# Will this change to a Trainium2 kernel pass its check?

The kernel runs 3 model parts in a row (tinyllama, hgrn, minicpm2) on the 8 cores of one Trainium2 chip. It is written with Tile and Bass and kept as a source tree under src/, which a build step joins into one file. The check builds it, runs it in the instruction-level simulator with the race detector on, and compares the outputs with a reference. The source before the change passes.

## The change

~~~diff
--- a/src/hgrn/plan.py
+++ b/src/hgrn/plan.py
@@ -9,7 +9,7 @@
     Buf("h_w_o", (CT, 2 * CORES, OWN), BF16, "t_attend", "h_ffn"),
     *weights.bufs("h_w_gate", KT, HID, 1, "t_attend", "h_ffn1"),
     *weights.bufs("h_w_up", KT, HID, 1, "t_attend", "h_ffn1"),
-    *weights.bufs("h_w_down", CORES * len(HID_TILES), OWN, 1, "t_wave3", "h_close"),
+    *weights.bufs("h_w_down", CORES * len(HID_TILES), OWN, 1, "t_wave3", "m_mix"),
     Buf("h_half_bias", (CT, 2), F32, "start", "h_mix"),
     *each("h_sq0", (P, 2, T), BF16, "t_wave0", "h_mix"),
     *each("h_ss0", (1, 2, T), BF16, "t_wave0", "h_mix"),
@@ -18,7 +18,7 @@
     *[Buf(f"h_{name}{m}", (CT, 3 if name == "pre" else 1, WIDEST), F32, "h_project", "h_mix") for m in range(2) for name in SCRATCH],
     *[b for m in range(2) for b in each(f"h_trail{m}_", (CT, 1, T), F32, "h_project", "h_mix")],
     *each("h_mixT", (CT, 2, T), BF16, "h_project", "h_mix"),
-    *each("h_x1", (P, 2, T), F32, "h_mix", "h_close"),
+    *each("h_x1", (P, 2, T), F32, "h_mix", "m_mix"),
     *each("h_sq", (P, 2, T), BF16, "h_mix", "h_ffn"),
     *each("h_gx", (P, 2, T), BF16, "h_mix", "h_ffn1"),
     *each("h_ss", (1, 2, T), BF16, "h_mix", "h_ffn1"),
--- a/src/minicpm2/plan.py
+++ b/src/minicpm2/plan.py
@@ -5,14 +5,14 @@
 ROW = PAST + 1
 QKV = G * 2 * E + 2 * E + E
 PLAN = [
-    Buf("m_v_sb", (P, B, POS_TILES * E), BF16, "h_close", "m_attend"),
+    Buf("m_v_sb", (P, B, POS_TILES * E), BF16, "m_qkv", "m_attend"),
     Buf("m_kT", (P, PAIRS, ROW), BF16, "t_mix", "m_attend"),
     Buf("m_w_once", (P, KT, (G + 2) * E), BF16, "h_ffn", "h_ffn1"),
     Buf("m_w_qkv", (P, KT, QKV), BF16, "h_ffn1", "m_qkv"),
     Buf("m_w_o", (E, G, D), BF16, "h_ffn", "m_mix"),
-    *weights.bufs("m_w_gate", KT, HID, 1, "h_mix", "m_ffn"),
-    *weights.bufs("m_w_up", KT, HID, 1, "h_mix", "m_ffn"),
-    Buf("m_w_down", (P, HID_TILES, D), BF16, "h_close", "m_ffn"),
+    *weights.bufs("m_w_gate", KT, HID, 1, "m_qkv", "m_ffn"),
+    *weights.bufs("m_w_up", KT, HID, 1, "m_qkv", "m_ffn"),
+    Buf("m_w_down", (P, HID_TILES, D), BF16, "m_qkv", "m_ffn"),
     Buf("m_rot", (P, P), BF16, "start", "m_qkv"),
     Buf("m_pick", (P, E), BF16, "start", "m_mix"),
     Buf("m_spread", (B, HEADS), BF16, "start", "m_attend"),
--- a/src/schedule.py
+++ b/src/schedule.py
@@ -99,7 +99,7 @@
     h_enter.send_sums(kit, 1)
     mark, send_mix = project(kit, 1)
     send_mix()
-    push(m_ffn.loads(kit) + m_qkv.loads(kit) + m_oproj.loads(kit), after=mark)
+    push(m_qkv.loads(kit) + m_oproj.loads(kit), after=mark)
     for c in range(COUNT):
         h_oproj.run(kit, c)
     behind, ahead = (h_ffn.gate_up(kit, c) for c in range(COUNT))
@@ -124,7 +124,7 @@
     outputs.store_kept(kit, 0, kit.outs[0])
     tok = done.turn(1, kit.kept["h_y"][1])
     mark = m_qkv.run(kit)
-    kit.stream.push(m_cache.value_loads(kit) + m_ffn.down_loads(kit), after=mark)
+    kit.stream.push(m_cache.value_loads(kit) + m_ffn.loads(kit) + m_ffn.down_loads(kit), after=mark)
     done.store(1, tok, kit.outs[1], after=mark)
     m_attention.scores(kit)
     m_attention.mix(kit)
~~~

## Review

The diff moves the pushes of m_ffn.loads in src/schedule.py behind m_qkv.run and changes birth and death phases of buffers in two plan files. What is the order of phases and pushes around the two hunks of src/schedule.py?

~~~text
$ cat -n src/schedule.py | sed -n '66,145p'
66	    t_attention.mix(kit, 1)
67	    t_oproj.send(kit, 1)
68	    t_attention.mix(kit, 0)
69	    t_oproj.send(kit, 0)
70	    kit.vectors.finish()
71	    h_project.biases(kit)
72	    m_setup.matrices(kit)
73	    evac = Evac(kit.nc)
74	    m_cache.turn_keys(kit, evac, range(0, 6))
75	    for c in range(COUNT):
76	        t_oproj.run(kit, c)
77	    m_cache.turn_keys(kit, evac, range(6, 12))
78	    wave = t_ffn.gate_up(kit, 0).wave_steps(4)
79	    mark = wave[0]()
80	    push(loads[4:] + t_ffn.down_loads(kit) + h_project.loads(kit) + h_oproj.loads(kit) + h_ffn.loads(kit), after=mark)
81	    steps.run(wave[1:])
82	    t_ffn.down(kit, 0)
83	def second_layer(kit):
84	    push = kit.stream.push
85	    wave = t_ffn.gate_up(kit, 1).wave_steps(4)
86	    steps.run(wave[:1])
87	    h_enter.fold_gain(kit)
88	    steps.run(wave[1:3])
89	    t_ffn.close(kit, 0)
90	    h_enter.send(kit, 0)
91	    steps.run(wave[3:])
92	    push(h_ffn.down_loads(kit))
93	    h_enter.send_sums(kit, 0)
94	    t_ffn.down(kit, 1)
95	    send_mix = project(kit, 0)[1]
96	    t_ffn.close(kit, 1)
97	    h_enter.send(kit, 1)
98	    send_mix()
99	    h_enter.send_sums(kit, 1)
100	    mark, send_mix = project(kit, 1)
101	    send_mix()
102	    push(m_ffn.loads(kit) + m_qkv.loads(kit) + m_oproj.loads(kit), after=mark)
103	    for c in range(COUNT):
104	        h_oproj.run(kit, c)
105	    behind, ahead = (h_ffn.gate_up(kit, c) for c in range(COUNT))
106	    steps.run(behind.steps()[:2])
107	    m_setup.blanks(kit)
108	    steps.run(ahead.steps())
109	    steps.run(behind.steps()[2:])
110	    with kit.tc.issue_after(behind.made.ins):
111	        m_qkv.double(kit)
112	    rest = h_ffn.down(kit, 0).steps()
113	    steps.run(h_ffn.down(kit, 1).steps())
114	    m_qkv.enter(kit)
115	    return rest
116	def project(kit, c):
117	    groups = h_project.steps(kit, c)
118	    first = groups[0]()
119	    kept = outputs.keep(kit, c, kit.kept["h_in"][c][0])
120	    steps.run(groups[1:])
121	    return first, lambda: h_oproj.send(kit, c, after=kept)
122	def third_layer(kit, rest):
123	    done = Outputs(kit)
124	    outputs.store_kept(kit, 0, kit.outs[0])
125	    tok = done.turn(1, kit.kept["h_y"][1])
126	    mark = m_qkv.run(kit)
127	    kit.stream.push(m_cache.value_loads(kit) + m_ffn.down_loads(kit), after=mark)
128	    done.store(1, tok, kit.outs[1], after=mark)
129	    m_attention.scores(kit)
130	    m_attention.mix(kit)
131	    m_oproj.run(kit, meanwhile=lambda: steps.run(rest))
132	    m_ffn.run(kit, meanwhile=lambda: last_stores(kit, done))
133	    m_close.run(kit)
134	def last_stores(kit, done):
135	    done.store(0, done.turn(0, kit.kept["h_y"][0]), kit.outs[1])
136	    outputs.store_kept(kit, 1, kit.outs[0])
~~~

In src/schedule.py, m_ffn.loads was pushed at line 102 ahead of m_qkv.loads, and the steps of h_ffn.down(kit, 0) are returned as rest, run at line 131 inside m_oproj.run. The diff names Buf phases; how does src/hgrn/plan.py lay out its buffers?

~~~text
$ cat -n src/hgrn/plan.py | sed -n '1,50p'
1	from src.common import weights
2	from src.common.arena import Buf, each, split_col
3	from src.common.chunks import T, WIDEST
4	from src.common.types import BF16, CORES, F32, P
5	from src.hgrn.config import CH, CT, D, HID, HID_TILES, KT, OWN, PAD
6	SCRATCH = ("pre", "keep", "lose")
7	PLAN = [
8	    *weights.bufs("h_w_yuf", KT, 3 * CH + PAD, 1, "t_attend", "h_mix"),
9	    Buf("h_w_o", (CT, 2 * CORES, OWN), BF16, "t_attend", "h_ffn"),
10	    *weights.bufs("h_w_gate", KT, HID, 1, "t_attend", "h_ffn1"),
11	    *weights.bufs("h_w_up", KT, HID, 1, "t_attend", "h_ffn1"),
12	    *weights.bufs("h_w_down", CORES * len(HID_TILES), OWN, 1, "t_wave3", "h_close"),
13	    Buf("h_half_bias", (CT, 2), F32, "start", "h_mix"),
14	    *each("h_sq0", (P, 2, T), BF16, "t_wave0", "h_mix"),
15	    *each("h_ss0", (1, 2, T), BF16, "t_wave0", "h_mix"),
16	    *split_col("h_rstd0_col", "h_project", "h_mix"),
17	    *each("h_rstd0", (P, T), F32, "h_project", "h_mix"),
18	    *[Buf(f"h_{name}{m}", (CT, 3 if name == "pre" else 1, WIDEST), F32, "h_project", "h_mix") for m in range(2) for name in SCRATCH],
19	    *[b for m in range(2) for b in each(f"h_trail{m}_", (CT, 1, T), F32, "h_project", "h_mix")],
20	    *each("h_mixT", (CT, 2, T), BF16, "h_project", "h_mix"),
21	    *each("h_x1", (P, 2, T), F32, "h_mix", "h_close"),
22	    *each("h_sq", (P, 2, T), BF16, "h_mix", "h_ffn"),
23	    *each("h_gx", (P, 2, T), BF16, "h_mix", "h_ffn1"),
24	    *each("h_ss", (1, 2, T), BF16, "h_mix", "h_ffn1"),
25	    *split_col("h_rstd_col", "h_ffn", "h_ffn1"),
26	    *each("h_rstd", (P, T), F32, "h_ffn", "h_ffn1"),
27	    *each("h_hid", (P, len(HID_TILES), T), BF16, "h_ffn", "h_close"),
28	    *each("h_y", (P, 2, T), BF16, "h_ffn", "m_close"),
29	]
~~~

The same diff lines use Buf, each and phase names such as h_close, m_qkv and m_mix. Where are Buf, the list of phases and the placement of buffers defined in src?

~~~text
$ grep -rnE 'h_close|m_mix|class Buf|Buf =|def each|def bufs|PHASES|class Arena|issue_after' src
src/minicpm2/plan.py:8:    Buf("m_v_sb", (P, B, POS_TILES * E), BF16, "h_close", "m_attend"),
src/minicpm2/plan.py:12:    Buf("m_w_o", (E, G, D), BF16, "h_ffn", "m_mix"),
src/minicpm2/plan.py:15:    Buf("m_w_down", (P, HID_TILES, D), BF16, "h_close", "m_ffn"),
src/minicpm2/plan.py:17:    Buf("m_pick", (P, E), BF16, "start", "m_mix"),
src/minicpm2/plan.py:20:    Buf("m_x_own", (P, 2, B), BF16, "h_close", "m_qkv"),
src/minicpm2/plan.py:34:    Buf("m_halves", (P, HEADS), BF16, "m_attend", "m_mix"),
src/minicpm2/plan.py:35:    Buf("m_mix", (E, B, G), BF16, "m_mix", "m_mix"),
src/minicpm2/plan.py:36:    Buf("m_part", (P, KT, B), BF16, "m_mix", "m_ffn"),
src/minicpm2/plan.py:37:    Buf("m_x1", (P, KT, B), F32, "m_mix", "m_close"),
src/minicpm2/oproj.py:10:    w, mix, part, got = kit.kept.pop("m_w_o"), kit.take("m_mix"), kit.take("m_part"), kit.boxes.next(0, B, KT)
src/schedule.py:110:    with kit.tc.issue_after(behind.made.ins):
src/common/outputs.py:7:    Buf("y_all", (BLOCK, max(BLOCKS), CORES * 2 * P), BF16, "h_close", "m_close"),
src/common/arena.py:10:class Buf:
src/common/arena.py:24:def each(name, shape, dtype, born, dies):
src/common/arena.py:58:class Arena:
src/common/epochs.py:15:    "h_close",
src/common/epochs.py:18:    "m_mix",
src/common/weights.py:8:def bufs(name, k, n, parts, born, dies, p=P):
src/hgrn/plan.py:12:    *weights.bufs("h_w_down", CORES * len(HID_TILES), OWN, 1, "t_wave3", "h_close"),
src/hgrn/plan.py:21:    *each("h_x1", (P, 2, T), F32, "h_mix", "h_close"),
src/hgrn/plan.py:27:    *each("h_hid", (P, len(HID_TILES), T), BF16, "h_ffn", "h_close"),
~~~

src/hgrn/plan.py lines 12, 21 and 27 show h_w_down, h_x1 and h_hid all dying at h_close, and the diff extends the first two to m_mix but not h_hid. The grep put Buf, each and Arena in src/common/arena.py. Do phases fix addresses alone, or also ordering?

~~~text
$ cat -n src/common/arena.py | sed -n '1,80p'
1	from dataclasses import dataclass
2	from concourse import mybir
3	from src.common.chunks import BLOCK, COUNT, H, fill
4	from src.common.epochs import INDEX
5	ALIGN = 64
6	LIMIT = 212_736
7	SMALL = 1024
8	SEED = 7
9	@dataclass(frozen=True)
10	class Buf:
11	    name: str
12	    shape: tuple
13	    dtype: object
14	    born: str
15	    dies: str
16	    @property
17	    def bytes(self):
18	        n = mybir.dt.size(self.dtype)
19	        for extent in self.shape[1:]:
20	            n *= extent
21	        return -(-n // ALIGN) * ALIGN
22	    def meets(self, other):
23	        return INDEX[self.born] <= INDEX[other.dies] and INDEX[other.born] <= INDEX[self.dies]
24	def each(name, shape, dtype, born, dies):
25	    return [Buf(f"{name}{c}", fill(shape, c), dtype, born, dies) for c in range(COUNT)]
26	def split_col(name, born, dies):
27	    out = each(name, (BLOCK, H), mybir.dt.float32, born, dies)
28	    return out + [Buf(f"{name}{c}_split", fill((BLOCK, 2, H), c), mybir.dt.bfloat16, born, dies) for c in range(COUNT)]
29	def fit(order):
30	    at, top, placed = {}, 0, []
31	    for b in order:
32	        spot = 0
33	        for lo, hi in sorted((at[p.name], at[p.name] + p.bytes) for p in placed if p.meets(b)):
34	            if spot + b.bytes <= lo:
35	                break
36	            spot = max(spot, hi)
37	        at[b.name] = spot
38	        top = max(top, spot + b.bytes)
39	        placed.append(b)
40	    return at, top
41	def pack(bufs, rounds=600):
42	    order = sorted(bufs, key=lambda b: (b.bytes < SMALL, INDEX[b.born] - INDEX[b.dies], -b.bytes))
43	    large = sum(b.bytes >= SMALL for b in bufs)
44	    at, top = fit(order)
45	    seed = SEED
46	    for _ in range(rounds):
47	        if top <= LIMIT:
48	            break
49	        seed = (seed * 1103515245 + 12345) % 2**31
50	        i, j = seed // 7 % large, seed // 7919 % large
51	        trial = list(order)
52	        trial.insert(j, trial.pop(i))
53	        found = fit(trial)
54	        if found[1] <= top:
55	            order, (at, top) = trial, found
56	    assert top <= LIMIT, f"the plan needs {top} bytes a partition"
57	    return at
58	class Arena:
59	    def __init__(self, pool, bufs):
60	        self.pool, self.bufs, self.at = pool, {b.name: b for b in bufs}, pack(bufs)
61	        assert len(self.bufs) == len(bufs), "two buffers of one name"
62	    def take(self, name):
63	        b = self.bufs.pop(name)
64	        return self.pool.tile(list(b.shape), b.dtype, name=name, offset=self.at[name])
65	    def again(self, name):
66	        b = self.bufs[name]
67	        return self.pool.tile(list(b.shape), b.dtype, name=name, offset=self.at[name])
68	    def take_chunks(self, name, count):
69	        return [self.take(f"{name}{i}") for i in range(count)]
~~~

The diff hunks leave open what the late steps read, because src/hgrn/plan.py line 27 keeps h_hid at h_close while src/schedule.py line 131 runs rest later. Which buffers do the down steps named at src/schedule.py line 112 take and read?

~~~text
$ cat -n src/hgrn/ffn.py | sed -n '1,70p'
1	from src.common import glu, norms
2	from src.common.stream import Load
3	from src.common.types import CORES, P
4	from src.common.weights import Weights, rows, zipped
5	from src.hgrn.config import D, HID_TILES, KT, OWN, OWNERS
6	def loads(kit):
7	    kit.kept["h_w_gu"] = pair = [Weights(kit, f"h_w_{name}", KT, 1) for name in ("gate", "up")]
8	    return zipped(*[w.loads((0, rows(kit.ins[f"hgrn_w_m{name}"]))) for w, name in zip(pair, ("gate", "up"))])
9	def down_loads(kit):
10	    tile = kit.take("h_w_down.0")
11	    kit.kept["h_w_down"] = Weights(kit, "h_w_down", CORES * len(HID_TILES), 1, [tile])
12	    return [Load(tile, ((tile[:], rows(kit.ins["hgrn_w_mdown"][:, kit.own_clipped(OWN, D)])),))]
13	def gate_up(kit, c):
14	    gx_all, ss_all = kit.kept["h_feed"][c]
15	    rstd, hid = kit.take(f"h_rstd{c}"), kit.take(f"h_hid{c}")
16	    factors = norms.Factors(kit, ss_all[0:OWNERS], f"h_rstd_col{c}", rstd, D)
17	    feed = [(k, gx_all[:, k // 2, k % 2, :]) for k in range(KT)]
18	    return glu.GateUp(kit, feed, kit.kept["h_w_gu"], HID_TILES, factors, hid, box(kit, c))
19	def box(kit, c):
20	    return kit.boxes.hidden(c)
21	def down(kit, c):
22	    y = kit.take(f"h_y{c}")
23	    kit.kept.setdefault("h_y", []).append(y)
24	    return glu.Down(kit, box(kit, c), kit.kept["h_w_down"], HID_TILES, kit.kept["h_x1"][c][:], y[:])
~~~

src/common/arena.py lines 22-40 place a buffer at the first gap clear of placed buffers whose phases meet; line 64 gives a fixed offset. src/hgrn/ffn.py line 24 has down read box, h_w_down and h_x1, not h_hid. Which minicpm2 buffers in the plan share phases m_qkv to m_mix?

~~~text
$ cat -n src/minicpm2/plan.py | sed -n '1,50p'
1	from src.common import weights
2	from src.common.arena import Buf
3	from src.common.types import BF16, CORES, F32, P
4	from src.minicpm2.config import B, D, E, G, HEADS, HID, HID_TILES, KT, PAIRS, PAST, POS_TILES
5	ROW = PAST + 1
6	QKV = G * 2 * E + 2 * E + E
7	PLAN = [
8	    Buf("m_v_sb", (P, B, POS_TILES * E), BF16, "h_close", "m_attend"),
9	    Buf("m_kT", (P, PAIRS, ROW), BF16, "t_mix", "m_attend"),
10	    Buf("m_w_once", (P, KT, (G + 2) * E), BF16, "h_ffn", "h_ffn1"),
11	    Buf("m_w_qkv", (P, KT, QKV), BF16, "h_ffn1", "m_qkv"),
12	    Buf("m_w_o", (E, G, D), BF16, "h_ffn", "m_mix"),
13	    *weights.bufs("m_w_gate", KT, HID, 1, "h_mix", "m_ffn"),
14	    *weights.bufs("m_w_up", KT, HID, 1, "h_mix", "m_ffn"),
15	    Buf("m_w_down", (P, HID_TILES, D), BF16, "h_close", "m_ffn"),
16	    Buf("m_rot", (P, P), BF16, "start", "m_qkv"),
17	    Buf("m_pick", (P, E), BF16, "start", "m_mix"),
18	    Buf("m_spread", (B, HEADS), BF16, "start", "m_attend"),
19	    Buf("m_qb", (P, (PAIRS + 1) * HEADS), BF16, "h_ffn1", "m_attend"),
20	    Buf("m_x_own", (P, 2, B), BF16, "h_close", "m_qkv"),
21	    Buf("m_sq", (P, KT, B), BF16, "m_qkv", "m_ffn"),
22	    Buf("m_xg", (P, KT, B), BF16, "m_qkv", "m_qkv"),
23	    Buf("m_rstd_col", (B, 1), F32, "m_qkv", "m_qkv"),
24	    Buf("m_rstd_split", (B, 2, 1), BF16, "m_qkv", "m_qkv"),
25	    Buf("m_rstd", (P, B), F32, "m_qkv", "m_qkv"),
26	    Buf("m_raw", (P, G + 1, B), BF16, "m_qkv", "m_qkv"),
27	    Buf("m_v_new", (B, 2, E), BF16, "m_qkv", "m_attend"),
28	    Buf("m_v_rep", (HEADS, P), BF16, "m_qkv", "m_attend"),
29	    Buf("m_p", (HEADS, ROW), BF16, "m_attend", "m_attend"),
30	    Buf("m_top", (HEADS, 1), F32, "m_attend", "m_attend"),
31	    Buf("m_sum", (HEADS, 1), F32, "m_attend", "m_attend"),
32	    Buf("m_pT", (P, POS_TILES + 3, HEADS), BF16, "m_attend", "m_attend"),
33	    Buf("m_diag", (HEADS, 2, HEADS), BF16, "h_ffn1", "m_attend"),
34	    Buf("m_halves", (P, HEADS), BF16, "m_attend", "m_mix"),
35	    Buf("m_mix", (E, B, G), BF16, "m_mix", "m_mix"),
36	    Buf("m_part", (P, KT, B), BF16, "m_mix", "m_ffn"),
37	    Buf("m_x1", (P, KT, B), F32, "m_mix", "m_close"),
38	    Buf("m_gx", (P, KT, B), BF16, "m_ffn", "m_ffn"),
39	    Buf("m_sq2", (P, KT, B), BF16, "m_ffn", "m_ffn"),
40	    Buf("m_rstd2", (B, 1), F32, "m_ffn", "m_ffn"),
41	    Buf("m_rstd2_split", (B, 2, 1), BF16, "m_ffn", "m_ffn"),
42	    Buf("m_rstd_t", (P, B), F32, "m_ffn", "m_ffn"),
43	    Buf("m_both", (P, 2, HID_TILES, B), F32, "m_ffn", "m_ffn"),
44	    Buf("m_act", (P, HID_TILES, B), F32, "m_ffn", "m_ffn"),
45	    Buf("m_hid", (P, HID_TILES, B), BF16, "m_ffn", "m_ffn"),
46	    Buf("m_last", (P, KT, B), BF16, "m_ffn", "m_close"),
47	    Buf("m_y", (P, KT, B), BF16, "m_close", "end"),
48	    Buf("m_y_tok", (B, D), BF16, "m_close", "end"),
49	]
~~~

src/common/arena.py orders phases through INDEX, and src/hgrn/ffn.py line 24 passes h_x1 and h_w_down to glu.Down. What is the phase order, and which other buffers do the plans in src/common declare?

~~~text
$ grep -rnE '^    "[a-z]+_?[a-z0-9]*",|Buf\(|INDEX|\*each\(|tile_pool|PLAN|^(P|T|B|H|E|G|D|KT|HID|OWN|CORES|CT|HID_TILES|PAST|WIDEST|BLOCKS?|COUNT|POS_TILES|PAIRS|HEADS)\b.*=' src/common
src/common/outputs.py:4:PLAN = [
src/common/outputs.py:5:    *each("y_tok", (BLOCK, H, 2 * P), BF16, "h_ffn1", "m_close"),
src/common/outputs.py:6:    *each("y_keep", (P, CORES, 2, T), BF16, "h_project", "m_ffn"),
src/common/outputs.py:7:    Buf("y_all", (BLOCK, max(BLOCKS), CORES * 2 * P), BF16, "h_close", "m_close"),
src/common/arena.py:4:from src.common.epochs import INDEX
src/common/arena.py:23:        return INDEX[self.born] <= INDEX[other.dies] and INDEX[other.born] <= INDEX[self.dies]
src/common/arena.py:25:    return [Buf(f"{name}{c}", fill(shape, c), dtype, born, dies) for c in range(COUNT)]
src/common/arena.py:28:    return out + [Buf(f"{name}{c}_split", fill((BLOCK, 2, H), c), mybir.dt.bfloat16, born, dies) for c in range(COUNT)]
src/common/arena.py:42:    order = sorted(bufs, key=lambda b: (b.bytes < SMALL, INDEX[b.born] - INDEX[b.dies], -b.bytes))
src/common/epochs.py:2:    "start",
src/common/epochs.py:3:    "t_qkv",
src/common/epochs.py:4:    "t_attend",
src/common/epochs.py:5:    "t_mix",
src/common/epochs.py:6:    "t_ffn",
src/common/epochs.py:7:    "t_wave0",
src/common/epochs.py:8:    "t_wave1",
src/common/epochs.py:9:    "t_wave2",
src/common/epochs.py:10:    "t_wave3",
src/common/epochs.py:11:    "h_project",
src/common/epochs.py:12:    "h_mix",
src/common/epochs.py:13:    "h_ffn",
src/common/epochs.py:14:    "h_ffn1",
src/common/epochs.py:15:    "h_close",
src/common/epochs.py:16:    "m_qkv",
src/common/epochs.py:17:    "m_attend",
src/common/epochs.py:18:    "m_mix",
src/common/epochs.py:19:    "m_ffn",
src/common/epochs.py:20:    "m_close",
src/common/epochs.py:21:    "end",
src/common/epochs.py:23:INDEX = {name: i for i, name in enumerate(ORDER)}
src/common/consts.py:5:PLAN = [
src/common/consts.py:6:    Buf("ident", (P, P), BF16, "start", "end"),
src/common/consts.py:7:    Buf("mask", (P, P), BF16, "start", "t_attend"),
src/common/consts.py:8:    Buf("turn", (P, P), BF16, "start", "m_attend"),
src/common/consts.py:9:    Buf("ones_col", (P, 1), BF16, "start", "end"),
src/common/consts.py:10:    Buf("minus_half", (P, 1), F32, "start", "end"),
src/common/consts.py:11:    Buf("vec_rows", (P, P), BF16, "start", "t_mix"),
src/common/consts.py:12:    Buf("vecs", (P, P), F32, "start", "end"),
src/common/chunks.py:4:COUNT = len(WIDTHS)
src/common/chunks.py:5:WIDEST = max(WIDTHS)
(53 lines in all)
~~~

src/minicpm2/plan.py line 8 onward shows m_v_sb, m_w_down, m_w_gate and m_w_up beside extended h_w_down and h_x1 from src/hgrn/plan.py. src/common/epochs.py lists the phases. Overlap handling by the pool was not shown. What constants size these buffers, and who uses m_w_gu?

~~~text
$ grep -rnE '^(P|CORES|D|E|G|B|KT|HID|OWN|CT|CH|PAD|PAST|PAIRS|HEADS|POS_TILES|HID_TILES|WIDTHS|BLOCKS?|T|H|L)(, .*)? = |h_w_down|h_w_gu|h_hid|m_w_gu|m_w_gate|m_w_down|tile_pool|def hidden|h_x1' src
src/minicpm2/config.py:2:B = 24
src/minicpm2/config.py:3:PAIRS = 12
src/minicpm2/config.py:4:D = 1536
src/minicpm2/config.py:5:KT = 12
src/minicpm2/config.py:6:G = 3
src/minicpm2/config.py:7:E = 64
src/minicpm2/config.py:8:PAST = 640
src/minicpm2/config.py:9:POS_TILES = 5
src/minicpm2/config.py:10:HEADS = B * G
src/minicpm2/config.py:11:HID = 480
src/minicpm2/config.py:12:HID_TILES = 4
src/minicpm2/plan.py:13:    *weights.bufs("m_w_gate", KT, HID, 1, "h_mix", "m_ffn"),
src/minicpm2/plan.py:15:    Buf("m_w_down", (P, HID_TILES, D), BF16, "h_close", "m_ffn"),
src/minicpm2/ffn.py:10:    kit.kept["m_w_gu"] = pair = [Weights(kit, f"m_w_{name}", KT, 1) for name in ("gate", "up")]
src/minicpm2/ffn.py:13:    w_down = kit.kept["m_w_down"] = kit.take("m_w_down")
src/minicpm2/ffn.py:21:    gate, up = kit.kept.pop("m_w_gu")
src/minicpm2/ffn.py:42:    down(kit, kit.kept.pop("m_w_down"), hid)
src/common/chunks.py:2:WIDTHS = (256, 128)
src/common/chunks.py:6:BLOCK = 128
src/common/chunks.py:7:BLOCKS = tuple(w // BLOCK for w in WIDTHS)
src/common/chunks.py:8:T, H = "t", "h"
src/common/boxes.py:4:HID_TILES = 4
src/common/boxes.py:38:    def hidden(self, c):
src/common/types.py:5:P = 128
src/common/types.py:6:CORES = 8
src/common/types.py:8:PAIRS = ("core_a", "core_b")
src/tinyllama/config.py:2:D = 2048
src/tinyllama/config.py:3:KT = 16
src/tinyllama/config.py:4:HEADS = 4
src/tinyllama/config.py:5:E = 64
src/tinyllama/config.py:6:HID = 704
src/tinyllama/config.py:7:OWN = 256
src/tinyllama/config.py:8:HID_TILES = (0, 128, 256, 384, 512, HID - 128)
src/hgrn/config.py:2:D = 1536
src/hgrn/config.py:3:KT = 12
src/hgrn/config.py:5:OWN = 256
src/hgrn/config.py:6:CH = 192
src/hgrn/config.py:7:CT = 96
src/hgrn/config.py:8:PAD = 128 - CT
src/hgrn/config.py:9:HID = 512
(51 lines in all)
~~~

The diff moves m_ffn.loads to the push at src/schedule.py line 127, and src/hgrn/ffn.py line 2 imports Load from src/common/stream.py. How does push order the loads, and on which engine do they issue?

~~~text
$ cat -n src/common/stream.py | sed -n '1,70p'
1	from dataclasses import dataclass
2	from concourse import mybir
3	RING = 24
4	SYNC = mybir.DependencyInfo(mybir.DependencyClass.Sync, mybir.DependencyReason.DATA)
5	@dataclass(frozen=True)
6	class Load:
7	    tile: object
8	    moves: tuple
9	class Stream:
10	    def __init__(self, tc):
11	        self.tc, self.nc, self.turn = tc, tc.nc, 0
12	        self.ring = [tc.alloc_semaphore(f"stream{i}") for i in range(RING)]
13	    def push(self, loads, after=None):
14	        for load in loads:
15	            sem = self.ring[self.turn % RING]
16	            self.turn += 1
17	            with self.tc.tile_critical(name=f"load{self.turn}", done={(sem, 16 * len(load.moves)): [load.tile[:]]}) as section:
18	                for out, src in load.moves:
19	                    self.nc.sync.dma_start(out=out, in_=src).then_inc(sem, 16)
20	            if after is not None:
21	                self.tc.add_manual_dep(section, after.ins.name, SYNC, reason="leave the DMA engines to the exchange")
22	def strips(out, src, count):
23	    n = src.shape[-1] // count
24	    cut = [slice(i * n, (i + 1) * n) for i in range(count)]
25	    return tuple((out[:, :, c], src[:, :, c]) if len(src.shape) == 3 else (out[:, c], src[:, c]) for c in cut)
26	def whole(tile, src, count=1):
27	    return Load(tile, strips(tile[:], src, count))
~~~

src/common/stream.py lines 13-21 put each load on nc.sync in push order, in a critical section with a ring semaphore. The diff lets m_w_gate, m_v_sb and m_w_down share bytes with h_hid, which dies at h_close. When does GateUp in src/common/glu.py last read hid and the weights?

~~~text
$ cat -n src/common/glu.py | sed -n '1,80p'
1	from src.common import norms
2	from src.common.matmul import accumulate
3	from src.common.types import ACT, P
4	class GateUp:
5	    def __init__(self, kit, feed, weights, tiles, factors, hid, box=None):
6	        self.kit, self.feed, self.weights, self.tiles, self.factors, self.hid = kit, feed, weights, tiles, factors, hid
7	        self.box = box
8	        self.waiting, self.held = [], False
9	    def steps(self):
10	        return [lambda i=i: self.tile(i) for i in range(len(self.tiles))]
11	    def wave_steps(self, parts):
12	        return [*[lambda n=n: self.wave(n, parts) for n in range(parts)], self.settle]
13	    def wave(self, n, parts):
14	        nc, t = self.kit.nc, self.hid.shape[-1]
15	        if n == 0:
16	            self.banks = [self.kit.bank("acc", [P, 2, t]) for _ in self.tiles]
17	            self.factors.sums()
18	        lo, hi = len(self.feed) * n // parts, len(self.feed) * (n + 1) // parts
19	        done = []
20	        for ps, first in zip(self.banks, self.tiles):
21	            for at, (k, x) in enumerate(self.feed[lo:hi], lo):
22	                for half, w in enumerate(self.weights):
23	                    last = at == len(self.feed) - 1
24	                    done.append(nc.tensor.matmul(ps[:, half, :], w.at(k, first, P), x, start=at == half == 0, stop=last, skip_group_check=True))
25	        if n == 0:
26	            self.factors.spread()
27	        return done[0]
28	    def settle(self):
29	        late = None
30	        for i, ps in enumerate(self.banks):
31	            now = self.halves(i, ps)
32	            late and late()
33	            late = now
34	        late()
35	    def tile(self, i):
36	        nc, lo, t = self.kit.nc, self.tiles[i], self.hid.shape[-1]
37	        if i == 0:
38	            self.factors.sums()
39	        ps = self.kit.bank("acc", [P, 2, t])
40	        for half, w in enumerate(self.weights):
41	            done = accumulate(nc, ps[:, half, :], [(w.at(k, lo, P), x) for k, x in self.feed])
42	        if i == 0:
43	            self.factors.spread()
44	        self.halves(i, ps)()
45	        return done
46	    def send(self):
47	        while self.waiting:
48	            i = self.waiting.pop(0)
49	            self.kit.line.gather(self.box[:, :, i : i + 2, :], self.hid[:, i : i + 2, :])
50	    def halves(self, i, ps):
51	        nc, t = self.kit.nc, self.hid.shape[-1]
52	        both, act = self.kit.glu_work(t)
53	        nc.vector.tensor_mul(both[:], ps[:], self.factors.out[:].unsqueeze(1).to_broadcast([P, 2, t]))
54	        nc.scalar.activation(act[:], both[:, 0, :], ACT.Silu)
55	        def join():
56	            self.made = nc.vector.tensor_mul(self.hid[:, i, :], act[:], both[:, 1, :])
57	            if self.box is not None and i % 2:
58	                self.waiting.append(i - 1)
59	                self.held or self.send()
60	        return join
61	def parts(kit, name, hid, w_down, part):
62	    tiles = range(hid.shape[1])
63	    def group(s):
64	        cols = [(2 * s + j) * P for j in range(2)]
65	        return [(lambda bank, j=j: bank[:, j, :], [(w_down.at(i, col, P), hid[:, i, :]) for i in tiles]) for j, col in enumerate(cols)]
66	    groups = [(group(s), part[:, s]) for s in range(part.shape[1])]
67	    kit.pipeline.run(name, groups, [P, 2, hid.shape[-1]], [hid, *w_down.tiles], kit.boxes.hid)
68	def close(kit, got, x1, out):
69	    nc = kit.nc
70	    ps = kit.bank("tr", list(x1.shape))
71	    for r in range(got.shape[1]):
72	        nc.tensor.matmul(ps[:].rearrange("p j t -> p (j t)"), kit.consts.ident[:], got[:, r].rearrange("p j t -> p (j t)"), start=r == 0, stop=r == got.shape[1] - 1)
73	    return nc.vector.tensor_add(out, ps[:], x1)
74	class Down:
75	    def __init__(self, kit, box, w_down, tiles, x1, out):
76	        self.kit, self.box, self.w, self.tiles, self.x1, self.out = kit, box, w_down, tiles, x1, out
77	        self.arrived = {}
78	    def steps(self):
79	        pairs = range(0, len(self.tiles), 2)
80	        return [*[lambda i=i: self.pair(i) for i in pairs], self.leave]
~~~

src/common/glu.py lines 46-60 issue the sends of hid inside join, ahead of the later pushes, unless held is set; close reads x1 at line 73, and leave is not yet shown. Which loads do the pushes of src/schedule.py hold, and which other plan buffers die by h_close?

~~~text
$ grep -rnE 'Load\(|whole\(|def (value_|down_)?loads|"h_(close|ffn1|ffn)"\)|\.held|def glu_work|pool\(' src
src/minicpm2/plan.py:10:    Buf("m_w_once", (P, KT, (G + 2) * E), BF16, "h_ffn", "h_ffn1"),
src/minicpm2/ffn.py:9:def loads(kit):
src/minicpm2/ffn.py:12:def down_loads(kit):
src/minicpm2/ffn.py:17:        Load(w_down, strips(w_down[:, 0 : HID_TILES - 1, :], rows(src[0:full, :]), 3) + strips(w_down[SKIP:P, HID_TILES - 1, :], src[full:HID, :], 3)),
src/minicpm2/cache.py:11:    return [Load(kit.boxes.hid, tuple((keys[:, i : i + step], src[:, i : i + step]) for i in range(0, B, step)))]
src/minicpm2/cache.py:12:def value_loads(kit):
src/minicpm2/cache.py:14:    return [whole(tile, source(kit, "v"))]
src/minicpm2/qkv.py:9:def loads(kit):
src/minicpm2/qkv.py:13:    return [Load(once, ((once[:, :, 0:n], q), (once[:, :, n : n + E], k), (once[:, :, n + E :], v)))]
src/minicpm2/oproj.py:5:def loads(kit):
src/minicpm2/oproj.py:7:    return [whole(w, kit.ins["minicpm2_w_o"].rearrange("(g e) n -> e g n", e=E), 3)]
src/schedule.py:34:    with tc.sbuf_pool(name="arena", bufs=1) as sbuf, tc.psum_pool(name="banks", bufs=1) as psum:
src/common/kit.py:36:    def glu_work(self, t):
src/common/stream.py:26:def whole(tile, src, count=1):
src/common/stream.py:27:    return Load(tile, strips(tile[:], src, count))
src/common/consts.py:45:    def loads(self):
src/common/consts.py:46:        return [Load(self.rows, tuple(self.moves))]
src/common/rope.py:4:    return Load(tok, ((tok[:, :, 0, :], src.rearrange("(j p) e -> p j e", p=P)),))
src/common/weights.py:19:    def loads(self, *sources, count=1):
src/common/weights.py:23:            out.append(Load(tile, sum(moves, ())))
src/common/glu.py:8:        self.waiting, self.held = [], False
src/common/glu.py:59:                self.held or self.send()
src/tinyllama/ffn.py:7:def loads(kit):
src/tinyllama/ffn.py:10:def down_loads(kit):
src/tinyllama/ffn.py:14:    loads = [Load(tile, strips(tile[:, 0, :], src[lo : lo + P, :], STRIPS)) for tile, lo in zip(w.tiles, HID_TILES[:-1])]
src/tinyllama/ffn.py:15:    return loads + [Load(last, strips(last[REPEATED:P, 0, :], src[HID - P + REPEATED : HID, :], STRIPS))]
src/tinyllama/embed.py:6:def loads(kit):
src/tinyllama/embed.py:8:    return [whole(x[j], kit.ins["tinyllama_x"][j * P : (j + 1) * P, :]) for j in range(TILES)]
src/tinyllama/embed.py:13:    return [whole(gain, kit.ins["tinyllama_g_a"].rearrange("(p k) -> p k", k=KT)), *tables]
src/tinyllama/qkv.py:7:def loads(kit):
src/tinyllama/qkv.py:9:    return [whole(w, kit.ins[f"tinyllama_w_{name}"].rearrange("(p k) n -> p k n", k=KT)) for name, w in kit.kept["t_w_qkv"].items()]
src/tinyllama/oproj.py:9:def loads(kit):
src/tinyllama/oproj.py:13:    return [*w.loads((0, rows(kit.ins["tinyllama_w_o"]))), Load(x, ((x[:], own),))]
src/hgrn/project.py:6:def loads(kit):
src/hgrn/plan.py:9:    Buf("h_w_o", (CT, 2 * CORES, OWN), BF16, "t_attend", "h_ffn"),
src/hgrn/plan.py:10:    *weights.bufs("h_w_gate", KT, HID, 1, "t_attend", "h_ffn1"),
src/hgrn/plan.py:11:    *weights.bufs("h_w_up", KT, HID, 1, "t_attend", "h_ffn1"),
src/hgrn/plan.py:12:    *weights.bufs("h_w_down", CORES * len(HID_TILES), OWN, 1, "t_wave3", "h_close"),
src/hgrn/plan.py:21:    *each("h_x1", (P, 2, T), F32, "h_mix", "h_close"),
src/hgrn/plan.py:22:    *each("h_sq", (P, 2, T), BF16, "h_mix", "h_ffn"),
(50 lines in all)
~~~

The fragment of Down seen at src/common/glu.py lines 74-80 ends before pair and leave, which run as rest at src/schedule.py line 131. Which arena buffers do those two methods read in phase m_mix, and does any of them die earlier in the changed plan?

~~~text
$ cat -n src/common/glu.py | sed -n '78,125p'
78	    def steps(self):
79	        pairs = range(0, len(self.tiles), 2)
80	        return [*[lambda i=i: self.pair(i) for i in pairs], self.leave]
81	    def pair(self, first):
82	        nc, t, last = self.kit.nc, self.out.shape[-1], len(self.tiles)
83	        if first == 0:
84	            self.ps = self.kit.bank("acc", [P, 2, t])
85	        for r in range(self.box.shape[1]):
86	            for i in range(first, min(first + 2, last)):
87	                for j in range(2):
88	                    begin, end = first == r == i == j == 0, r == self.box.shape[1] - 1 and i == last - 1
89	                    lhsT = self.w.at(r * last + i, j * P, P)
90	                    done = nc.tensor.matmul(self.ps[:, j, :], lhsT, self.box[:, r, i, :], start=begin, stop=end, skip_group_check=True)
91	                    self.arrived.setdefault(first // 2, done)
92	    def leave(self):
93	        self.kit.nc.vector.tensor_add(self.out, self.ps[:], self.x1)
~~~

src/common/glu.py lines 81-93 show that the late steps read self.w, self.box, self.ps and self.x1, and hid is not among them. The grep listing was cut at 40 of 50 lines; src/hgrn/plan.py, where it broke off, was printed whole earlier. Do the extended phases of h_w_down and h_x1 suffice for the check?

## Verdict

1. The change pushes m_ffn.loads after m_qkv.run (src/schedule.py:126-127), starts four minicpm2 weight and value buffers at m_qkv, and extends h_w_down and h_x1 to m_mix.
2. The weightiest risk is reuse of bytes that the late h_ffn.down steps still need. They are built at schedule.py:112 and run at line 131. src/common/glu.py:81-93 reads weights, box and x1 there; src/hgrn/ffn.py:24 names h_w_down and h_x1. Without the extension, a new load could lie there and wait for a later reader. With m_mix as death, Buf.meets (src/common/arena.py:22-39) keeps the moved buffers off both. Closed.
3. h_hid still dies at h_close. glu.py:46-60 writes and sends it in gate_up, before line 127, unless held is set; Down does not read it. Closed on program order; completion of the send was not followed.
4. The weights are taken by m_ffn.loads (src/minicpm2/ffn.py:10) at line 127 and popped (line 21) in m_ffn, likely from the run at line 132, so the loads precede their use. Likely closed.
5. src/common/stream.py:13-21 uses 24 semaphores in turn. The order of loads shifts; how Tile orders reuse was not read. Open, weighed low.
6. Memory: the lives of h_w_down and h_x1 grow to m_mix while gate and up leave h_mix to h_close. The packing was not computed, so fit is open but likely. Other late readers of early-dying buffers were not fully listed.

Forecast: passes.

## The check

~~~text
tile_stack_tinyllama_hgrn_minicpm2.py: 47 modules, 1579 lines
Relative error of output 0 in the simulator: 4.787e-03
Relative error of output 1 in the simulator: 6.377e-03
Relative error of output 2 in the simulator: 6.126e-03
1 passed
~~~

## What the pass rests on

The check passed with three small relative errors, so the extended phases sufficed, though the output does not show why. The guard most in view is the phase m_mix for h_w_down and h_x1. How does the Tile library treat a fixed-offset tile taken over an unreleased one?

~~~text
$ grep -rnE 'waiting for tile slot|overlap|def release|offset=|offset:|__del__|weakref' lib/concourse/tile.py
(library or docs, not printed)
~~~

The fixed offsets at src/common/arena.py line 64 are the outcome of greedy packing, so a shorter phase matters when another tile lands there. What plan buffers with births from t_attend on does the tinyllama side declare, with which phases?

~~~text
$ grep -rnE 'Buf\(|each\(|bufs\(|split_col\(' src/tinyllama
src/tinyllama/plan.py:7:    *[Buf(f"t_x{j}", (P, D), BF16, "start", "start") for j in range(TILES)],
src/tinyllama/plan.py:8:    Buf("norm_junk0", (P, D), BF16, "start", "start"),
src/tinyllama/plan.py:9:    Buf("norm_junk1", (P, D), BF16, "start", "start"),
src/tinyllama/plan.py:10:    Buf("t_gain_raw", (P, KT), BF16, "start", "start"),
src/tinyllama/plan.py:11:    Buf("t_gain", (P, KT), F32, "start", "start"),
src/tinyllama/plan.py:12:    Buf("t_fac", (P, TILES), F32, "start", "t_qkv"),
src/tinyllama/plan.py:13:    Buf("t_fac_split", (P, 2, TILES), BF16, "t_qkv", "t_qkv"),
src/tinyllama/plan.py:14:    Buf("t_hT", (P, KT, TOKENS), BF16, "start", "t_qkv"),
src/tinyllama/plan.py:15:    Buf("t_w_q", (P, KT, HEADS * E), BF16, "start", "t_qkv"),
src/tinyllama/plan.py:16:    *[Buf(f"t_w_{name}", (P, KT, E), BF16, "start", "t_qkv") for name in "kv"],
src/tinyllama/plan.py:17:    Buf("t_w_kk", (P, KT, 2 * E), BF16, "start", "t_qkv"),
src/tinyllama/plan.py:18:    Buf("t_cos_tok", (P, TILES, 4, 32), BF16, "start", "t_qkv"),
src/tinyllama/plan.py:19:    Buf("t_sin_tok", (P, TILES, 4, 32), BF16, "start", "t_qkv"),
src/tinyllama/plan.py:20:    *[Buf(f"t_{name}", (P, TOKENS), BF16, "start", "t_qkv") for name in ("cos", "sin")],
src/tinyllama/plan.py:21:    *[Buf(f"t_rstd_{name}", (P, TOKENS), F32, "t_qkv", "t_qkv") for name in "kq"],
src/tinyllama/plan.py:22:    *[Buf(f"t_raw{m}", (P, TOKENS), BF16, "t_qkv", "t_qkv") for m in range(3)],
src/tinyllama/plan.py:23:    *[Buf(f"t_tmp{m}", (P, TOKENS), BF16, "t_qkv", "t_qkv") for m in range(3)],
src/tinyllama/plan.py:24:    *[Buf(name, (P, TOKENS), BF16, "t_qkv", "t_attend") for name in ("t_q0", "t_q1", "t_k")],
src/tinyllama/plan.py:25:    Buf("t_v", (P, TILES, E), BF16, "t_qkv", "t_attend"),
src/tinyllama/plan.py:26:    *[Buf(f"t_p{j}", (P, HEADS, (j + 1) * P), BF16, "t_attend", "t_attend") for j in range(TILES)],
src/tinyllama/plan.py:27:    *[Buf(f"t_pT{j}", (P, j + 1, HEADS, P), BF16, "t_attend", "t_attend") for j in range(TILES)],
src/tinyllama/plan.py:28:    *[Buf(f"t_{name}{j}", (P, HEADS), F32, "t_attend", "t_attend") for j in range(TILES) for name in ("top", "sum")],
src/tinyllama/plan.py:29:    *each("t_mixT", (P, 2, T), BF16, "t_attend", "t_mix"),
src/tinyllama/plan.py:30:    *weights.bufs("t_w_o", KT, OWN, 1, "start", "t_mix"),
src/tinyllama/plan.py:31:    Buf("t_x_own", (BLOCK, TOKENS // BLOCK, OWN), BF16, "start", "t_mix"),
src/tinyllama/plan.py:32:    *each("t_x1", (P, 2, T), F32, "t_mix", "h_project"),
src/tinyllama/plan.py:33:    Buf("t_sq", (P, 2, WIDEST), BF16, "t_mix", "t_mix"),
src/tinyllama/plan.py:34:    *each("t_gx", (P, 2, T), BF16, "t_mix", "t_ffn"),
src/tinyllama/plan.py:35:    *each("t_ss", (1, 2, T), BF16, "t_mix", "t_ffn"),
src/tinyllama/plan.py:36:    *split_col("t_rstd_col", "t_ffn", "t_wave3"),
src/tinyllama/plan.py:37:    *each("t_rstd", (P, T), F32, "t_ffn", "t_wave3"),
src/tinyllama/plan.py:38:    *[b for name in ("gate", "up") for b in weights.bufs(f"t_w_{name}", KT, HID, GU_PARTS, "start", [f"t_wave{i}" for i in range(GU_PARTS)])],
src/tinyllama/plan.py:39:    *weights.bufs("t_w_down", len(HID_TILES), D, len(HID_TILES), "start", "h_project"),
src/tinyllama/plan.py:40:    *each("t_hid", (P, len(HID_TILES), T), BF16, "t_ffn", "h_project"),
src/tinyllama/plan.py:41:    *each("t_y", (P, 2, T), BF16, "t_ffn", "m_close"),
~~~

The line list for minicpm2 showed value_loads in src/minicpm2/cache.py, pushed first at src/schedule.py line 127, ahead of the moved loads. When does it take m_v_sb?

~~~text
$ cat -n src/minicpm2/cache.py | sed -n '1,40p'
1	from src.common.stream import Load, whole
2	from src.common.types import BF16, P
3	from src.minicpm2.config import B, E, PAIRS, PAST, POS_TILES
4	LOADS = 4
5	def source(kit, which):
6	    return kit.ins[f"minicpm2_{which}_past"][:, 0].rearrange("b (p j) e -> p b (j e)", p=P)
7	def key_loads(kit):
8	    n = POS_TILES * E
9	    kit.kept["m_k_sb"] = keys = kit.boxes.hid[:, 0 : B * n].rearrange("p (b n) -> p b n", n=n)
10	    src, step = source(kit, "k"), B // LOADS
11	    return [Load(kit.boxes.hid, tuple((keys[:, i : i + step], src[:, i : i + step]) for i in range(0, B, step)))]
12	def value_loads(kit):
13	    kit.kept["m_v_sb"] = tile = kit.take("m_v_sb")
14	    return [whole(tile, source(kit, "v"))]
15	def turn_keys(kit, evac, pairs=range(PAIRS)):
16	    nc = kit.nc
17	    kT = kit.kept.get("m_kT")
18	    if kT is None:
19	        kT = kit.kept["m_kT"] = kit.take("m_kT")
20	    keys = kit.kept["m_k_sb"]
21	    for i in pairs:
22	        ps = kit.bank("tr", [P, POS_TILES, P], dtype=BF16)
23	        for j in range(POS_TILES):
24	            for half in range(2):
25	                nc.tensor.transpose(ps[E * half : E * half + E, j, :], keys[:, 2 * i + half, j * E : (j + 1) * E], kit.consts.ident[:])
26	        evac.copy(kT[:, i, 0:PAST], ps[:].rearrange("p j n -> p (j n)"))
~~~

src/minicpm2/cache.py line 13 takes m_v_sb inside value_loads, so at src/schedule.py line 127; its reader was not shown. The grep in lib/concourse/tile.py did not show slot handling; the tinyllama plan lists phases without offsets. Does the check fail when h_w_down again dies at h_close?

The last phase of h_w_down, m_mix in the changed plan, keeps its 16-bit weights apart from every buffer born in m_qkv, m_attend or m_mix. The late Down steps run at src/schedule.py:131 still read them. With h_close the packing may place m_v_sb or a moved weight tile on those bytes. A load of line 127 then likely needs a slot whose last reader comes later in the tensor order, behind attention that needs the loaded values, so the build should find a cycle of waits.

~~~diff
--- a/src/hgrn/plan.py
+++ b/src/hgrn/plan.py
@@ -9,7 +9,7 @@
     Buf("h_w_o", (CT, 2 * CORES, OWN), BF16, "t_attend", "h_ffn"),
     *weights.bufs("h_w_gate", KT, HID, 1, "t_attend", "h_ffn1"),
     *weights.bufs("h_w_up", KT, HID, 1, "t_attend", "h_ffn1"),
-    *weights.bufs("h_w_down", CORES * len(HID_TILES), OWN, 1, "t_wave3", "m_mix"),
+    *weights.bufs("h_w_down", CORES * len(HID_TILES), OWN, 1, "t_wave3", "h_close"),
     Buf("h_half_bias", (CT, 2), F32, "start", "h_mix"),
     *each("h_sq0", (P, 2, T), BF16, "t_wave0", "h_mix"),
     *each("h_ss0", (1, 2, T), BF16, "t_wave0", "h_mix"),
~~~

Deadlock at the build: Tile's scheduler likely reports a tile slot wait, with a tile born in m_qkv waiting for the release of h_w_down, whose late readers stand behind it. The simulator should not run.

~~~text
tile_stack_tinyllama_hgrn_minicpm2.py: 47 modules, 1579 lines
E   concourse.bass_interp.DeadlockException: Deadlock detected!
E   Tile m_v_sb_2713 (needed by I-3433, InstRemoteWaitInc from src/common/stream.py:17) is waiting for a slot of tag 'offset=158016 bytes=15360 bufs=1 align_bytes=32' of pool 'arena' (bufs=1); live tiles on the bytes of that tag's free slots: h_w_down.0_1666.
E   If tiles on the same bytes must be live at the same time, give one of them other bytes, for example with offset= or a larger ring window.
Core 0 deadlocked waiting for tile slot m_v_sb_2713 (space=SB, bytes=1966080, tag=Some("offset=158016 bytes=15360 bufs=1 align_bytes=32_arena_95")) in I-3433
(cores stuck: [0]; every core's waits and its program are in check.log)
1 failed
~~~

## Why

The changed kernel passes with h_w_down living to m_mix in src/hgrn/plan.py. The steps of h_ffn.down(kit, 0), run as rest at src/schedule.py:131, still read h_w_down after line 127 has pushed the load of m_v_sb. In src/common/arena.py, fit gives buffers that share a phase separate bytes. Putting only h_w_down back to h_close, with m_v_sb born in m_qkv, made Tile's scheduler report a deadlock at the build: m_v_sb waited for a slot on bytes where h_w_down.0 was live. The runs do not isolate the longer life of h_x1 or the later push of m_ffn.loads. In these versions m_v_sb and h_w_down shared a phase in both that passed (h_close before the change, m_qkv and m_attend after it) and none in the one that failed.

Read before the verdict: src/schedule.py:66-145, src/hgrn/plan.py:1-50, src/common/arena.py:1-80, src/hgrn/ffn.py:1-70, src/minicpm2/plan.py:1-50, src/common/stream.py:1-70, src/common/glu.py:1-80, src/common/glu.py:78-125.
